# Will this change to a Trainium2 kernel pass its check?

The kernel runs 3 model parts in a row (wan, longf, mobilellm) on the 8 cores of one Trainium2 chip. It is written with Tile and Bass and kept as a source tree under src/, which a build step joins into one file. The check builds it, runs it in the instruction-level simulator with the race detector on, and compares the outputs with a reference. The source before the change passes.

## The change

~~~diff
--- a/src/common/order.py
+++ b/src/common/order.py
@@ -5,10 +5,12 @@
 def chain(*stages):
     for s in stages:
         yield from s
-def first(n, stage):
-    for _ in range(n):
-        next(stage, None)
-        yield
+def play(*steps):
+    for stage, n in steps:
+        if n is None:
+            drain(stage)
+        for _ in range(n or 0):
+            next(stage, None)
 def along(main, *lanes):
     owed = [0.0] * len(lanes)
     for step, _ in enumerate(main):
--- a/src/common/residual.py
+++ b/src/common/residual.py
@@ -1,20 +1,22 @@
 LAG = 3
 def share_and_add(ctx, name, part_buf, recv_buf, chunks, product, finish, ahead, add):
-    net, lines, sent = ctx.net, ctx.net.pair_lines(chunks), []
+    net, lines, sent, late = ctx.net, ctx.net.pair_lines(chunks), [], None
+    def send(c, ps):
+        part, recv = ctx.arena.next(part_buf), ctx.arena.next(recv_buf)
+        finish(c, part, ps)
+        sent.append((recv, net.swap(f"{name}.{c}", recv, part, lines[c])))
+        ahead(c, part)
     def join(c):
         recv, t = sent[c]
         net.land(t, ctx.nc.vector)
         add(c, recv)
         net.retire(f"{name}.{c}", ctx.nc.vector)
-    for c in range(chunks):
-        part, recv = ctx.arena.next(part_buf), ctx.arena.next(recv_buf)
-        finish(c, part, product(c))
-        sent.append((recv, net.swap(f"{name}.{c}", recv, part, lines[c])))
-        ahead(c, part)
-        if c >= LAG:
-            join(c - LAG)
-        yield
-    for c in range(max(0, chunks - LAG), chunks):
-        join(c)
+    for c in range(chunks + 1 + LAG):
+        ps = product(c) if c < chunks else None
+        if late is not None:
+            send(c - 1, late)
+        late = ps
+        if c > LAG:
+            join(c - LAG - 1)
         yield
 
--- a/src/wan/attention.py
+++ b/src/wan/attention.py
@@ -27,7 +27,10 @@
         if j == 0:
             out[g] = ctx.banks.take(AV, (128, 4, 128), F32)
         accumulate(nc, out[g][:, j, :], [(v[:, 128 * i:128 * i + 128], pT[u][:, b, :]) for b, v in enumerate(values)])
+    def keep(u):
+        t, i = divmod(u, HEADS)
         if i in (3, 5):
-            nc.vector.tensor_add(mix[t][:, 4 * g:4 * g + j + 1, :], out[g][:, 0:j + 1, :], wide(vec.col("b_v", 4 * g, j + 1), 128))
-    yield from pipeline(2 * HEADS, (0, scores), (1, weights), (2, turn), (3, sums))
+            g, n = i // 4, i % 4 + 1
+            nc.vector.tensor_add(mix[t][:, 4 * g:4 * g + n, :], out[g][:, 0:n, :], wide(vec.col("b_v", 4 * g, n), 128))
+    yield from pipeline(2 * HEADS, (0, scores), (1, weights), (2, turn), (4, keep), (3, sums))
 
--- a/src/wan/cross.py
+++ b/src/wan/cross.py
@@ -4,26 +4,35 @@
 from src.common.tables import LN_EXP
 from src.common.types import ACT, ALU, AXIS, F32
 from src.common.vectors import wide
-from src.wan.config import KT
-from src.wan.proj import query_scale, row_sums
+from src.wan.config import HEADS, KT
+from src.wan.proj import query_scale
 S, TR, AV, ACC = (4, 5, 6, 7), (3,), (2,), (0, 1)
 def queries(ctx, t, xb, cq, stat, stat_in):
     nc, a, vec = ctx.nc, ctx.arena, ctx.vecs["wan"]
-    sq = a.next("csq")
-    for g, n in ((0, 4), (1, 2)):
-        ps = ctx.banks.take(ACC, (128, n, 128), F32)
+    sq, ps = a.next("csq"), {}
+    def products(g, n):
+        ps[g] = ctx.banks.take(ACC, (128, n, 128), F32)
         for j in range(n):
             i = 4 * g + j
             w = ctx.stream.get(f"w_cq.{i // 3}", shape=(12, 384))
             at = 128 * (i % 3)
-            accumulate(nc, ps[:, j, :], [(w[:, k, at:at + 128], xb[:, k, :]) for k in range(KT)])
-            if j == 1 and g == 0:
-                yield
+            accumulate(nc, ps[g][:, j, :], [(w[:, k, at:at + 128], xb[:, k, :]) for k in range(KT)])
+    def keep(g, n):
         rows = slice(4 * g, 4 * g + n)
-        nc.vector.tensor_add(cq[:, rows, :], ps[:], wide(vec.col("b_cq", 4 * g, n), 128))
+        nc.vector.tensor_add(cq[:, rows, :], ps[g][:], wide(vec.col("b_cq", 4 * g, n), 128))
         nc.scalar.activation(sq[:, rows, :], cq[:, rows, :], ACT.Square)
-        yield
-    ctx.sums[t] = row_sums(ctx, ACC, f"cq{t}", sq, stat, stat_in, [slice(0, 128)])
+    products(0, 4)
+    yield
+    products(1, 2)
+    keep(0, 4)
+    yield
+    keep(1, 2)
+    yield
+    ps = ctx.banks.take(ACC, (128, 1), F32)
+    accumulate(nc, ps[:], [(sq[:, i, :], ctx.consts.ones[:, 0:1]) for i in range(HEADS)])
+    yield
+    nc.vector.tensor_copy(stat[:], ps[:])
+    ctx.sums[t] = ctx.net.swap(f"cq{t}", stat_in, stat)
     yield
 def attend(ctx, t, cq, stat, stat_in, rc, mix):
     nc, a, vec = ctx.nc, ctx.arena, ctx.vecs["wan"]
@@ -32,9 +41,12 @@
         ps[u], st[u] = ctx.banks.take(S, (128, 2, 256), F32), a.next("st")
         for j in range(2):
             nc.tensor.matmul(ps[u][:, j, :], cq[:, 2 * u + j, :], ck[:, 2 * u + j, :], start=True, stop=True)
+    yield
+    for u in range(3):
         nc.vector.tensor_reduce(st[u][:, 0:2], ps[u][:], axis=AXIS.X, op=ALU.max, negate=True)
     yield
     query_scale(ctx, f"cq{t}", ctx.sums[t], stat, stat_in, rc)
+    yield
     def weights(u):
         p[u] = a.next("p")
         nc.vector.tensor_scalar(st[u][:, 2:4], st[u][:, 0:2], rc[:], None, op0=ALU.mult)
@@ -55,8 +67,9 @@
         for j in range(2):
             i = 2 * u + j
             accumulate(nc, out[g][:, i - 4 * g, :], [(cv[:, b, 128 * i:128 * i + 128], pT[u][:, 2 * j + b, :]) for b in range(2)])
+    def keep(u):
         if u:
-            n = 4 if u == 1 else 2
+            g, n = u // 2, 4 if u == 1 else 2
             nc.vector.tensor_add(mix[:, 4 * g:4 * g + n, :], out[g][:, 0:n, :], wide(vec.col("b_cv", 4 * g, n), 128))
-    yield from pipeline(3, (0, weights), (1, turn), (2, sums))
+    yield from pipeline(3, (0, weights), (1, turn), (3, keep), (2, sums))
 
--- a/src/wan/ffn.py
+++ b/src/wan/ffn.py
@@ -13,8 +13,8 @@
     h = a["h2T"]
     ps = ctx.banks.take((3,), (128, 128), F32)
     column_sums(ctx, ps[:], [xb[:, k, :] for k in range(KT)])
+    yield
     nc.scalar.mul(mean[:], ps[:], 1.0 / D)
-    yield
     for c in range(3):
         rows = slice(4 * c, 4 * c + 4)
         nc.vector.tensor_sub(cen[:, rows, :], res[:, rows, :], mean[:].unsqueeze(1).broadcast_to([128, 4, 128]))
@@ -22,6 +22,7 @@
     yield
     ps = ctx.banks.take((3,), (128, 128), F32)
     column_sums(ctx, ps[:], [sq[:, k, :] for k in range(KT)])
+    yield
     rsqrt(ctx, rstd[:], ps[:], D, EPS)
     yield
     for c in range(3):
@@ -29,7 +30,7 @@
         nc.vector.tensor_mul(cen[:, rows, :], cen[:, rows, :], rstd[:].unsqueeze(1).broadcast_to([128, 4, 128]))
         for k in range(4 * c, 4 * c + 4):
             nc.vector.tensor_scalar(h[:, t, k, :], cen[:, k, :], a["mod_plus"][:, 1, k:k + 1], mod(ctx, 3, k), op0=ALU.mult, op1=ALU.add)
-    yield
+        yield
 def up(ctx, tiles, t=None):
     nc, vec, hid, h = ctx.nc, ctx.vecs["wan"], ctx.arena["hid"], ctx.arena["h2T"]
     for m in tiles:
--- a/src/wan/layer.py
+++ b/src/wan/layer.py
@@ -1,4 +1,4 @@
-from src.common.order import along, chain, drain
+from src.common.order import drain, play
 from src.wan import attention, cross, ffn, ln1, mod, proj, reduce, source, start
 from src.wan.config import HEADS, T
 from src.wan.proj import TURN
@@ -8,8 +8,9 @@
     ctx.stream.ahead(3)
     start.source_vectors(ctx)
     start.vectors(ctx)
+    ctx.stream.ahead(4)
     start.memory_rows(ctx)
-    ctx.stream.ahead(6)
+    ctx.stream.ahead(3)
     start.more_vectors(ctx)
     fetch_more()
     ctx.consts.cast()
@@ -27,8 +28,6 @@
     sent = mod.post(ctx)
     start.products(ctx)
     start.source_products(ctx)
-    drain(start.memory(ctx), source.project(ctx))
-    ctx.source_sent = source.send(ctx)
     start.rotary(ctx)
     ln1.residual(ctx, 1, res[1])
     mod.land(ctx, sent)
@@ -67,6 +66,10 @@
     ctx.q_sums = proj.row_sums(ctx, TURN, "q", sq, a["qstat"], a["qstat_in"], [slice(0, 128), slice(128, 256)])
     ctx.arrivals = [*ctx.net.forward(ctx.k_sent), *ctx.net.forward(ctx.v_sent)]
     yield
+def source_positions(ctx):
+    yield from start.memory(ctx)
+    yield from source.project(ctx)
+    ctx.source_sent = source.send(ctx)
 def before_attention(ctx, res):
     proj.query_scale(ctx, "q", ctx.q_sums, ctx.arena["qstat"], ctx.arena["qstat_in"], ctx.arena["rq"])
     ctx.vecs["wan"].turn(TURN)
@@ -80,30 +83,32 @@
     a, net, nc = ctx.arena, ctx.net, ctx.nc
     ctx.k_in, ctx.v_in, ctx.sums = [a.next("k_in") for _ in range(3)], [a.next("v_in") for _ in range(3)], {}
     res = begin(ctx, fetch_more)
-    k = keys(ctx)
-    for _ in range(HEADS + 2):
-        next(k)
-    drain(along(values(ctx), (k, 0, 1)), queries(ctx))
-    drain(before_attention(ctx, res), prepare)
-    ctx.stream.hold(net, ctx.arrivals[-1])
+    k, v, pieces = keys(ctx), values(ctx), before_attention(ctx, res)
+    play((k, HEADS + 2), (v, 2), (k, None), (v, None), (queries(ctx), None), (source_positions(ctx), None), (pieces, None), (prepare, None))
     for t in ctx.arrivals:
         net.land(t, nc.tensor)
     k_tiles = [a["k_own"], *ctx.k_in]
     v_rows = [v[:, t, :] for v in (a["v_own"], *ctx.v_in) for t in range(2)]
     mix, xb, cq, stat, stat_in, rc = ([a.next(n) for _ in range(2)] for n in ("mixT", "xb", "cqT", "cstat", "cstat_in", "rc"))
+    look = attention.attend(ctx, k_tiles, v_rows, mix)
     out = [reduce.attention_out(ctx, t, "w_o", mix[t], res[t], xb[t], 2, "in_o") for t in range(2)]
     query = [cross.queries(ctx, t, xb[t], cq[t], stat[t], stat_in[t]) for t in range(2)]
-    drain(along(attention.attend(ctx, k_tiles, v_rows, mix), (out[0], 9, 1)))
+    play((look, 10), (out[0], 1), (look, 1), (out[0], 1), (look, 1), (out[0], 1), (look, 1), (out[0], 1), (look, 1),
+         (out[0], 1), (look, 1), (out[0], 1), (look, None), (out[0], 1), (query[0], 1))
     for name in ("k_near", "k_far", "k_hop", "v_near", "v_far", "v_hop"):
         net.retire(name, nc.tensor)
     mix2, xb2 = [a.next("mixT") for _ in range(2)], [a.next("xb") for _ in range(2)]
     seek = [cross.attend(ctx, t, cq[t], stat[t], stat_in[t], rc[t], mix2[t]) for t in range(2)]
     out2 = [reduce.attention_out(ctx, t, "w_co", mix2[t], res[t], xb2[t], None, "in_co") for t in range(2)]
-    drain(query[0], along(seek[0], (chain(reduce.add_bias(ctx, res[0], 2), out[1]), 0, 1)))
-    drain(along(out2[0], (chain(query[1], reduce.add_bias(ctx, res[1], 2)), 2, 1)))
-    drain(along(seek[1], (ffn.norm(ctx, 0, res[0], xb2[0]), 0, 1)))
-    drain(along(out2[1], (ffn.up(ctx, range(0, 9), 0), 2, 1.5)))
-    drain(along(ffn.norm(ctx, 1, res[1], xb2[1]), (reduce.add_bias(ctx, res[0], 1), 0, 1)), ffn.up(ctx, range(0, 9), 1),
-          reduce.add_bias(ctx, res[1], 1), ffn.up(ctx, range(9, 18)))
+    norm = [ffn.norm(ctx, t, res[t], xb2[t]) for t in range(2)]
+    play((query[0], 1), (out[1], 1), (query[0], 2), (out[1], 1), (query[0], 1), (out[1], 1), (seek[0], 1), (out[1], 1), (seek[0], 3),
+         (out[1], 1), (seek[0], 1), (out[1], 1), (seek[0], 1), (out[1], 1), (query[1], 1), (seek[0], 1), (query[1], 2), (seek[0], None),
+         (reduce.add_bias(ctx, res[0], 2), None), (out2[0], 1), (query[1], 1), (out2[0], 1), (query[1], 1), (out2[0], 1), (seek[1], 1), (out2[0], 1),
+         (seek[1], 3), (out2[0], 1), (seek[1], 1), (out2[0], 1), (seek[1], 1), (out2[0], 1), (norm[0], 1), (seek[1], 1), (norm[0], 1),
+         (seek[1], None), (reduce.add_bias(ctx, res[1], 2), None), (out2[1], 1), (norm[0], 2), (out2[1], 1), (norm[0], 1), (out2[1], 1), (norm[0], 1), (out2[1], 1),
+         (norm[0], 1))
+    up = [ffn.up(ctx, range(18), t) for t in range(2)]
+    play((up[0], 3), (out2[1], 1), (up[0], 1), (out2[1], 1), (up[0], 1), (out2[1], 1), (norm[1], 1), (up[0], 1), (norm[1], 1),
+         (reduce.add_bias(ctx, res[0], 1), None), (up[0], 1), (norm[1], 1), (up[0], 1), (norm[1], None), (up[0], None), (reduce.add_bias(ctx, res[1], 1), None), (up[1], None))
     drain(ffn.down(ctx, res, half_done))
 
--- a/src/wan/plan.py
+++ b/src/wan/plan.py
@@ -10,23 +10,23 @@
         Buf("b_vrows", (16, 128), BF16, s, s), Buf("b_vcols", (128, 16), F32, s, s),
         Buf("e_vrows", (24, 128), BF16, s, "w_mod"), Buf("e_vcols", (128, 24), F32, s, "w_q"),
         Buf("w_vrows", (96, 128), BF16, s, "w_mem"), Buf("w_vcols", (128, 96), F32, s, "w_down"),
-        Buf("s_vrows", (8, 128), BF16, s, "w_mod"), Buf("s_vcols", (128, 8), F32, s, "w_mod"),
-        Buf("bg", (128, 12), F32, s, "w_q"), Buf("gg", (128, 2), F32, s, "w_mod"), Buf("bg_source", (128, 2), F32, s, "w_mod"),
+        Buf("s_vrows", (8, 128), BF16, s, "w_mod"), Buf("s_vcols", (128, 8), F32, s, "w_mem"),
+        Buf("bg", (128, 12), F32, s, "w_q"), Buf("gg", (128, 2), F32, s, "w_mem"), Buf("bg_source", (128, 2), F32, s, "w_mem"),
         Buf("mod_own", (128, 9), F32, s, "w_mod"), Buf("mod_rows", (9, 128), F32, s, "w_mod"),
         Buf("mods_rows", (72, 128), F32, s, "w_mod"), Buf("mods", (128, 72), F32, s, "w_down"),
         Buf("mod_plus", (128, 2, KT), F32, s, "w_up"), Buf("mod_bias", (128, 3, KT), F32, s, "w_down"),
         Buf("x_rows", (128, 2, 1536), BF16, s, "w_mod"), Buf("n_rows", (128, 2, 1536), BF16, s, "w_mod"),
         Buf("bn", (128, 2, 3, 6), F32, s, s), Buf("mv", (128, 2, 2), F32, s, s),
         Buf("nT", (128, 2, KT, 128), BF16, s, "w_mod"),
-        Buf("mem_rows", (128, 2, 1536), BF16, s, "w_mod"), Buf("memT", (128, KT, MEM), BF16, s, "w_mod"),
-        Buf("ck_part", (128, 2, MEM), BF16, s, "w_q"), Buf("cv_part", (128, 2, 192), BF16, s, "w_q"),
-        Buf("ck_sq", (128, 2, MEM), BF16, s, "w_mod"), Buf("ck_sum", (1, MEM), F32, s, "w_q"), Buf("ck_sums", (8, MEM), F32, s, "w_mem"),
+        Buf("mem_rows", (128, 2, 1536), BF16, s, "w_mem"), Buf("memT", (128, KT, MEM), BF16, "w_q", "w_mem"),
+        Buf("ck_part", (128, 2, MEM), BF16, "w_mem", "w_mem"), Buf("cv_part", (128, 2, 192), BF16, "w_mem", "w_mem"),
+        Buf("ck_sq", (128, 2, MEM), BF16, "w_mem", "w_mem"), Buf("ck_sum", (1, MEM), F32, "w_mem", "w_mem"), Buf("ck_sums", (8, MEM), F32, s, "w_mem"),
         Buf("xres", (128, KT, 128), F32, s, "w_down", copies=2),
         Buf("hT", (128, 2, KT, 128), BF16, "w_mod", "w_q"),
         Buf("cs_rows", (128, 2, 2, 64), BF16, s, "w_mod"), Buf("cs_twice", (128, 2, 2, 128), BF16, s, "w_mod"),
         Buf("cosT", (128, T), F32, s, "w_q"), Buf("sinT", (128, T), F32, s, "w_q"),
-        Buf("xg", (128, 2, T), BF16, "w_kv", "w_mem", copies=3), Buf("sq", (128, 6, T), BF16, "w_kv", "w_mem", copies=2),
-        Buf("t1", (128, 2, T), F32, "w_kv", "w_mem", copies=2), Buf("t3", (128, 2, T), F32, "w_kv", "w_mem", copies=3),
+        Buf("xg", (128, 2, T), BF16, "w_kv", "w_q", copies=2), Buf("sq", (128, 6, T), BF16, "w_kv", "w_q"),
+        Buf("t1", (128, 2, T), F32, "w_kv", "w_q", copies=2), Buf("t3", (128, 2, T), F32, "w_kv", "w_kv", copies=3),
         Buf("kstat", (128, T), F32, "w_kv", "w_q"), Buf("kstat_in", (128, T), F32, s, "w_kv"),
         Buf("rk", (128, T), F32, "w_kv", "w_mem", copies=2),
         Buf("qstat", (128, 2), F32, s, "w_down"), Buf("qstat_in", (128, 2), F32, s, "w_down"), Buf("rq", (128, 2), F32, s, "w_down"),
@@ -60,11 +60,11 @@
         out.append(Load(f"{w}.{c}", ((0, 128, (12, n)), None, tall(ins["wan_" + w], slice(384 * c, 384 * c + n)))))
     for c in range(3):
         tall12("w_mod", c)
-    out.append(Load("w_ckv", ((0, 128, (12, 192)), None, tall(ins["wan_w_ck"], slice(0, 192))),
-                    ((12 * 192, 128, (12, 192)), None, tall(ins["wan_w_cv"], slice(0, 192)))))
     for w in ("w_k", "w_v", "w_q"):
         for c in range(2):
             tall12(w, c)
+    out.append(Load("w_ckv", ((0, 128, (12, 192)), None, tall(ins["wan_w_ck"], slice(0, 192))),
+                    ((12 * 192, 128, (12, 192)), None, tall(ins["wan_w_cv"], slice(0, 192)))))
     for w in ("w_o", "w_cq", "w_co"):
         for c in range(2):
             if w == "w_cq":
~~~

## Review

Which files make up src/, so that the arena and the banks can be located?

~~~text
$ wc -l src/*
    1 src/NAME
  206 src/build.py
   60 src/common/arena.py
   39 src/common/consts.py
   15 src/common/context.py
   99 src/common/exchange.py
    5 src/common/fetch.py
   16 src/common/layernorm.py
    6 src/common/matmul.py
   19 src/common/norms.py
   29 src/common/order.py
    7 src/common/rank0.py
   19 src/common/residual.py
   27 src/common/softmax.py
   43 src/common/stream.py
    9 src/common/tables.py
    9 src/common/transpose.py
    6 src/common/types.py
   28 src/common/vectors.py
   35 src/longf/attention.py
   10 src/longf/config.py
   21 src/longf/handover.py
   19 src/longf/layer.py
   19 src/longf/output.py
   36 src/longf/plan.py
   30 src/longf/qkv.py
    7 src/longf/specs.py
   24 src/longf/start.py
   49 src/longf/sublayer.py
   11 src/main.py
   35 src/mobilellm/attention.py
   10 src/mobilellm/config.py
   37 src/mobilellm/handover.py
   36 src/mobilellm/layer.py
   44 src/mobilellm/plan.py
   39 src/mobilellm/qkv.py
    6 src/mobilellm/specs.py
   24 src/mobilellm/start.py
   70 src/mobilellm/sublayer.py
   50 src/schedule.py
   32 src/wan/attention.py
   11 src/wan/config.py
   61 src/wan/cross.py
   78 src/wan/ffn.py
  108 src/wan/layer.py
   24 src/wan/ln1.py
   50 src/wan/mod.py
   19 src/wan/output.py
   81 src/wan/plan.py
   67 src/wan/proj.py
   33 src/wan/reduce.py
   52 src/wan/source.py
   12 src/wan/specs.py
   48 src/wan/start.py
 1931 total
~~~

The listing shows src/common/arena.py with 60 lines. How does the arena place buffers over the lifetimes given in Buf, and what checks overlap?

~~~text
$ cat -n src/common/arena.py | sed -n '1,60p'
1	from dataclasses import dataclass
2	from concourse import bass, mybir
3	BANK = 2048
4	LIMIT = 212_800
5	@dataclass(frozen=True)
6	class Buf:
7	    name: str
8	    shape: tuple
9	    dtype: object
10	    first: str
11	    last: str
12	    copies: int = 1
13	    @property
14	    def slot_bytes(self):
15	        n = 1
16	        for d in self.shape[1:]:
17	            n *= d
18	        return -(-n * mybir.dt.size(self.dtype) // 32) * 32
19	    @property
20	    def bytes(self):
21	        return self.slot_bytes * self.copies
22	def place(bufs, stages):
23	    at = {s: i for i, s in enumerate(stages)}
24	    span = {b.name: (at[b.first], at[b.last]) for b in bufs}
25	    placed = {}
26	    for b in sorted(bufs, key=lambda b: -b.bytes * (1 + span[b.name][1] - span[b.name][0])):
27	        lo, hi = span[b.name]
28	        assert lo <= hi, b.name
29	        taken = sorted((placed[o.name], placed[o.name] + o.bytes) for o in bufs
30	                       if o.name in placed and span[o.name][0] <= hi and lo <= span[o.name][1])
31	        off = 0
32	        for a, z in taken:
33	            if off + b.bytes <= a:
34	                break
35	            off = max(off, z)
36	        assert off + b.bytes <= LIMIT, f"SBUF plan: no room for {b.name}"
37	        placed[b.name] = off
38	    return placed
39	class Arena:
40	    def __init__(self, pool, bufs, stages):
41	        self.pool, self.bufs = pool, {b.name: b for b in bufs}
42	        assert len(self.bufs) == len(bufs), "two buffers of one name"
43	        self.offsets, self.made, self.turn = place(bufs, stages), {}, {}
44	    def __getitem__(self, name):
45	        if name not in self.made:
46	            self.made[name] = self.next(name)
47	        return self.made[name]
48	    def next(self, name):
49	        b = self.bufs[name]
50	        turn = self.turn[name] = self.turn.get(name, -1) + 1
51	        off = self.offsets[name] + b.slot_bytes * (turn % b.copies)
52	        return self.pool.tile(list(b.shape), b.dtype, name=f"{name}_{turn}", offset=off)
53	class Banks:
54	    def __init__(self, pool):
55	        self.pool, self.turn, self.count = pool, {}, 0
56	    def take(self, ring, shape, dtype):
57	        turn = self.turn[ring] = self.turn.get(ring, -1) + 1
58	        self.count += 1
59	        bank = ring[turn % len(ring)]
60	        return self.pool.tile(list(shape), dtype, name=f"ps{self.count}", offset=bank * BANK)
~~~

The listing shows src/wan/layer.py with 108 lines. In what order did begin in the old layer run its pieces?

~~~text
$ cat -n src/wan/layer.py | sed -n '1,80p'
1	from src.common.order import along, chain, drain
2	from src.wan import attention, cross, ffn, ln1, mod, proj, reduce, source, start
3	from src.wan.config import HEADS, T
4	from src.wan.proj import TURN
5	def begin(ctx, fetch_more):
6	    a = ctx.arena
7	    start.inputs(ctx)
8	    ctx.stream.ahead(3)
9	    start.source_vectors(ctx)
10	    start.vectors(ctx)
11	    start.memory_rows(ctx)
12	    ctx.stream.ahead(6)
13	    start.more_vectors(ctx)
14	    fetch_more()
15	    ctx.consts.cast()
16	    mod.activate(ctx)
17	    for t in range(2):
18	        ln1.stats(ctx, t)
19	    mod.condition(ctx)
20	    part = mod.own_part(ctx)
21	    for t in range(2):
22	        ln1.normalize(ctx, t)
23	        next(part)
24	    res = [a.next("xres") for _ in range(2)]
25	    ln1.residual(ctx, 0, res[0])
26	    drain(part)
27	    sent = mod.post(ctx)
28	    start.products(ctx)
29	    start.source_products(ctx)
30	    drain(start.memory(ctx), source.project(ctx))
31	    ctx.source_sent = source.send(ctx)
32	    start.rotary(ctx)
33	    ln1.residual(ctx, 1, res[1])
34	    mod.land(ctx, sent)
35	    ln1.modulate(ctx)
36	    return res
37	def keys(ctx):
38	    a, nc, vec = ctx.arena, ctx.nc, ctx.vecs["early"]
39	    sq, sums = a.next("sq"), []
40	    def done(j, xg):
41	        t3 = a.next("t3")
42	        proj.rope(ctx, xg, lambda t1, t2: nc.vector.tensor_add(t3[:], t1[:], t2[:]))
43	        sums.append(t3)
44	    yield from proj.heads(ctx, "w_k", lambda k: a["hT"][:, :, k, :], lambda i: vec.col("g_kn", i), lambda i: a["bg"][:, 6 + i:7 + i],
45	                          lambda i: vec.col("b_k", i), sq, done)
46	    t = proj.post_key_sums(ctx, "kstat", sq, "kstat", "kstat_in")
47	    yield
48	    rk = a.next("rk")
49	    proj.key_scale(ctx, "kstat", t, "kstat", "kstat_in", rk)
50	    wide = rk[:].unsqueeze(1).broadcast_to([128, 2, T])
51	    for j in range(3):
52	        nc.vector.tensor_mul(a["k_own"][:, 2 * j:2 * j + 2, :], sums[j][:], wide)
53	    ctx.k_sent = ctx.net.gather("k", *ctx.k_in, a["k_own"])
54	    yield
55	def values(ctx):
56	    a = ctx.arena
57	    yield from proj.values(ctx, "w_v", lambda t, k: a["hT"][:, t, k, :], a["v_own"])
58	    ctx.v_sent = ctx.net.gather("v", *ctx.v_in, a["v_own"])
59	    yield
60	def queries(ctx):
61	    a, nc, vec = ctx.arena, ctx.nc, ctx.vecs["early"]
62	    sq = a.next("sq")
63	    def done(j, xg):
64	        proj.rope(ctx, xg, lambda t1, t2: nc.vector.tensor_add(a["qT"][:, 2 * j:2 * j + 2, :], t1[:], t2[:]))
65	    yield from proj.heads(ctx, "w_q", lambda k: a["hT"][:, :, k, :], lambda i: vec.col("g_qn", i), lambda i: a["bg"][:, i:i + 1],
66	                          lambda i: vec.col("b_q", i), sq, done)
67	    ctx.q_sums = proj.row_sums(ctx, TURN, "q", sq, a["qstat"], a["qstat_in"], [slice(0, 128), slice(128, 256)])
68	    ctx.arrivals = [*ctx.net.forward(ctx.k_sent), *ctx.net.forward(ctx.v_sent)]
69	    yield
70	def before_attention(ctx, res):
71	    proj.query_scale(ctx, "q", ctx.q_sums, ctx.arena["qstat"], ctx.arena["qstat_in"], ctx.arena["rq"])
72	    ctx.vecs["wan"].turn(TURN)
73	    yield
74	    yield from source.finish(ctx, ctx.source_sent)
75	    ctx.net.retire("source", ctx.nc.vector)
76	    mod.biases(ctx)
77	    for r in res:
78	        yield from reduce.add_bias(ctx, r, 0)
79	def run(ctx, fetch_more, prepare, half_done):
80	    a, net, nc = ctx.arena, ctx.net, ctx.nc
~~~

The change rewrites the steps of cross.queries and cross.attend. Which bank rings and tile turns does src/wan/cross.py have in the old form?

~~~text
$ cat -n src/wan/cross.py | sed -n '1,61p'
1	from src.common.matmul import accumulate
2	from src.common.order import pipeline
3	from src.common.softmax import flip
4	from src.common.tables import LN_EXP
5	from src.common.types import ACT, ALU, AXIS, F32
6	from src.common.vectors import wide
7	from src.wan.config import KT
8	from src.wan.proj import query_scale, row_sums
9	S, TR, AV, ACC = (4, 5, 6, 7), (3,), (2,), (0, 1)
10	def queries(ctx, t, xb, cq, stat, stat_in):
11	    nc, a, vec = ctx.nc, ctx.arena, ctx.vecs["wan"]
12	    sq = a.next("csq")
13	    for g, n in ((0, 4), (1, 2)):
14	        ps = ctx.banks.take(ACC, (128, n, 128), F32)
15	        for j in range(n):
16	            i = 4 * g + j
17	            w = ctx.stream.get(f"w_cq.{i // 3}", shape=(12, 384))
18	            at = 128 * (i % 3)
19	            accumulate(nc, ps[:, j, :], [(w[:, k, at:at + 128], xb[:, k, :]) for k in range(KT)])
20	            if j == 1 and g == 0:
21	                yield
22	        rows = slice(4 * g, 4 * g + n)
23	        nc.vector.tensor_add(cq[:, rows, :], ps[:], wide(vec.col("b_cq", 4 * g, n), 128))
24	        nc.scalar.activation(sq[:, rows, :], cq[:, rows, :], ACT.Square)
25	        yield
26	    ctx.sums[t] = row_sums(ctx, ACC, f"cq{t}", sq, stat, stat_in, [slice(0, 128)])
27	    yield
28	def attend(ctx, t, cq, stat, stat_in, rc, mix):
29	    nc, a, vec = ctx.nc, ctx.arena, ctx.vecs["wan"]
30	    ck, cv, ps, p, pT, st, out = a["ck"], a["cv"], {}, {}, {}, {}, {}
31	    for u in range(3):
32	        ps[u], st[u] = ctx.banks.take(S, (128, 2, 256), F32), a.next("st")
33	        for j in range(2):
34	            nc.tensor.matmul(ps[u][:, j, :], cq[:, 2 * u + j, :], ck[:, 2 * u + j, :], start=True, stop=True)
35	        nc.vector.tensor_reduce(st[u][:, 0:2], ps[u][:], axis=AXIS.X, op=ALU.max, negate=True)
36	    yield
37	    query_scale(ctx, f"cq{t}", ctx.sums[t], stat, stat_in, rc)
38	    def weights(u):
39	        p[u] = a.next("p")
40	        nc.vector.tensor_scalar(st[u][:, 2:4], st[u][:, 0:2], rc[:], None, op0=ALU.mult)
41	        ctx.tables.use(LN_EXP)
42	        for j in range(2):
43	            nc.scalar.activation(p[u][:, 256 * j:256 * j + 256], ps[u][:, j, :], ACT.Exp, bias=st[u][:, 2 + j:3 + j], scale=rc[:], accum_out=st[u][:, 4 + j:5 + j])
44	    def turn(u):
45	        nc.vector.reciprocal(st[u][:, 6:8], st[u][:, 4:6])
46	        for j in range(2):
47	            part = p[u][:, 256 * j:256 * j + 256]
48	            nc.vector.tensor_scalar(part, part, st[u][:, 6 + j:7 + j], None, op0=ALU.mult)
49	        pT[u] = a.next("pT")
50	        flip(ctx, TR, p[u][:, 0:512], [(128 * b, 128) for b in range(4)], pT[u][:, 0:4, :], nc.vector.tensor_copy)
51	    def sums(u):
52	        g = u // 2
53	        if u != 1:
54	            out[g] = ctx.banks.take(AV, (128, 4, 128), F32)
55	        for j in range(2):
56	            i = 2 * u + j
57	            accumulate(nc, out[g][:, i - 4 * g, :], [(cv[:, b, 128 * i:128 * i + 128], pT[u][:, 2 * j + b, :]) for b in range(2)])
58	        if u:
59	            n = 4 if u == 1 else 2
60	            nc.vector.tensor_add(mix[:, 4 * g:4 * g + n, :], out[g][:, 0:n, :], wide(vec.col("b_cv", 4 * g, n), 128))
61	    yield from pipeline(3, (0, weights), (1, turn), (2, sums))
~~~

The change delays finish behind the next product in share_and_add. Which banks and tiles do the product and the finish in src/wan/reduce.py use?

~~~text
$ cat -n src/wan/reduce.py | sed -n '1,33p'
1	from src.common.matmul import accumulate
2	from src.common.residual import share_and_add
3	from src.common.types import F32
4	from src.common.vectors import wide
5	from src.wan.mod import mod
6	ACC = (0, 1)
7	def attention_out(ctx, t, weight, mix, res, xb, scale, recv):
8	    nc, xa = ctx.nc, {}
9	    def product(c):
10	        ps = ctx.banks.take(ACC, (128, 4, 128), F32)
11	        for j in range(4):
12	            m = 4 * c + j
13	            w, at = ctx.stream.get(f"{weight}.{m // 6}", shape=(6, 768)), 128 * (m % 6)
14	            accumulate(nc, ps[:, j, :], [(w[:, i, at:at + 128], mix[:, i, :]) for i in range(6)])
15	        return ps
16	    def finish(c, part, ps):
17	        if scale is None:
18	            nc.scalar.copy(part[:], ps[:])
19	        else:
20	            nc.vector.tensor_mul(part[:], ps[:], wide(mod(ctx, scale, 4 * c, 4), 128))
21	    def ahead(c, part):
22	        xa[c] = ctx.arena.next("xa")
23	        nc.gpsimd.tensor_add(xa[c][:], res[:, 4 * c:4 * c + 4, :], part[:])
24	    def add(c, got):
25	        nc.vector.tensor_add(xb[:, 4 * c:4 * c + 4, :], xa[c][:], got[:])
26	        nc.gpsimd.tensor_add(res[:, 4 * c:4 * c + 4, :], xa[c][:], got[:])
27	    yield from share_and_add(ctx, f"{weight}{t}", "part", recv, 3, product, finish, ahead, add)
28	def add_bias(ctx, res, row):
29	    nc, bias = ctx.nc, ctx.arena["mod_bias"]
30	    for c in range(3):
31	        rows = res[:, 4 * c:4 * c + 4, :]
32	        nc.gpsimd.tensor_add(rows, rows, wide(bias[:, row, 4 * c:4 * c + 4], 128))
33	    yield
~~~

The change shifts the yields of ffn.norm and the calls of ffn.up. Which tiles and banks do these and ffn.down use?

~~~text
$ cat -n src/wan/ffn.py | sed -n '1,78p'
1	from src.common.matmul import accumulate, parts
2	from src.common.norms import column_sums, rsqrt
3	from src.common.residual import share_and_add
4	from src.common.tables import GELU
5	from src.common.types import ACT, ALU, F32
6	from src.common.vectors import wide
7	from src.wan.config import D, EPS, FF_OWN, KT, T, UP_TILES
8	from src.wan.mod import mod
9	ACC = (0, 1, 2, 3, 4, 5, 6, 7)
10	def norm(ctx, t, res, xb):
11	    nc, a = ctx.nc, ctx.arena
12	    mean, rstd, cen, sq = (a.next(n) for n in ("mean", "rstd", "cen", "sq2"))
13	    h = a["h2T"]
14	    ps = ctx.banks.take((3,), (128, 128), F32)
15	    column_sums(ctx, ps[:], [xb[:, k, :] for k in range(KT)])
16	    nc.scalar.mul(mean[:], ps[:], 1.0 / D)
17	    yield
18	    for c in range(3):
19	        rows = slice(4 * c, 4 * c + 4)
20	        nc.vector.tensor_sub(cen[:, rows, :], res[:, rows, :], mean[:].unsqueeze(1).broadcast_to([128, 4, 128]))
21	        nc.scalar.activation(sq[:, rows, :], cen[:, rows, :], ACT.Square)
22	    yield
23	    ps = ctx.banks.take((3,), (128, 128), F32)
24	    column_sums(ctx, ps[:], [sq[:, k, :] for k in range(KT)])
25	    rsqrt(ctx, rstd[:], ps[:], D, EPS)
26	    yield
27	    for c in range(3):
28	        rows = slice(4 * c, 4 * c + 4)
29	        nc.vector.tensor_mul(cen[:, rows, :], cen[:, rows, :], rstd[:].unsqueeze(1).broadcast_to([128, 4, 128]))
30	        for k in range(4 * c, 4 * c + 4):
31	            nc.vector.tensor_scalar(h[:, t, k, :], cen[:, k, :], a["mod_plus"][:, 1, k:k + 1], mod(ctx, 3, k), op0=ALU.mult, op1=ALU.add)
32	    yield
33	def up(ctx, tiles, t=None):
34	    nc, vec, hid, h = ctx.nc, ctx.vecs["wan"], ctx.arena["hid"], ctx.arena["h2T"]
35	    for m in tiles:
36	        n = min(384, FF_OWN - 384 * (m // 3))
37	        w = ctx.stream.get(f"w_up.{m // 3}", shape=(12, n))
38	        at, size = 128 * (m % 3), min(128, FF_OWN - 128 * m)
39	        if t is None:
40	            ps = ctx.banks.take(ACC, (128, T), F32)
41	            out, dst = parts(ps[:size], 2), hid[:size, m, :]
42	            accumulate(nc, out, [(w[:, k, at:at + size], h[:, :, k, :]) for k in range(KT)])
43	        else:
44	            ps = ctx.banks.take(ACC, (128, 128), F32)
45	            dst = hid[:size, m, 128 * t:128 * t + 128]
46	            accumulate(nc, ps[:size], [(w[:, k, at:at + size], h[:, t, k, :]) for k in range(KT)])
47	        ctx.tables.use(GELU)
48	        nc.scalar.activation(dst, ps[:size], ACT.Gelu_apprx_tanh, bias=vec.col("b_up", m)[:size])
49	        yield
50	def down(ctx, res, half_done):
51	    nc, a, hid, out = ctx.nc, ctx.arena, ctx.arena["hid"], ctx.arena["x3T"]
52	    def product(c):
53	        slot = f"w_down.{c}"
54	        w, last = ctx.stream.get(slot, shape=(17, 256)), ctx.stream.get(slot, 17 * 256, 64, (256,))
55	        ps = ctx.banks.take(ACC, (128, 2, T), F32)
56	        for j in range(2):
57	            at = 128 * j
58	            accumulate(nc, ps[:, j, :], [(w[:, k, at:at + 128], hid[:, k, :]) for k in range(UP_TILES - 1)]
59	                       + [(last[:, at:at + 128], hid[0:64, UP_TILES - 1, :])])
60	        return ps
61	    def finish(c, part, ps):
62	        nc.vector.tensor_mul(_pair(part), ps[:], wide(mod(ctx, 5, 2 * c, 2), T))
63	    def ahead(c, part):
64	        for t in range(2):
65	            rows = res[t][:, 2 * c:2 * c + 2, :]
66	            nc.gpsimd.tensor_add(rows, rows, _pair(part)[:, :, 128 * t:128 * t + 128])
67	    def add(c, got):
68	        for t in range(2):
69	            tok = slice(128 * t, 128 * t + 128)
70	            nc.vector.tensor_add(out[:, 2 * c:2 * c + 2, tok], res[t][:, 2 * c:2 * c + 2, :], _pair(got)[:, :, tok])
71	        if c < 3:
72	            for m in (2 * c, 2 * c + 1):
73	                nc.gpsimd.tensor_copy(a["x3b"][:, :, m, :], out[:, m, :].rearrange("p (b t) -> p b t", t=32))
74	        if c == 2:
75	            half_done()
76	    yield from share_and_add(ctx, "w_down", "part", "in_down", 6, product, finish, ahead, add)
77	def _pair(part):
78	    return part[:].rearrange("p a b -> p (a b)").rearrange("p (m t) -> p m t", m=2)
~~~

The steps show three PSUM tiles open on ring (0, 1) when out[1] takes its second product: its own first product, the row sums of query[0], and the new one. Which pages of docs/ explain manual offsets, the order in which the scheduler issues instructions, and slot waits?

~~~text
$ grep -rnE 'offset=N|manual_schedule|slot wait|slot_wait|offset tile|placed at|same bytes' docs
(library or docs, not printed)
~~~

The listing shows src/schedule.py with 50 lines. How does the Wan layer join the other layers, and what are prepare and fetch_more?

~~~text
$ cat -n src/schedule.py | sed -n '1,50p'
1	from src.common import consts
2	from src.common.arena import Arena, Banks
3	from src.common.context import Ctx
4	from src.common.exchange import Net
5	from src.common.order import chain, drain
6	from src.common.rank0 import store
7	from src.common.stream import Stream, ring_buf
8	from src.common.tables import Tables
9	from src.common.types import BF16
10	from src.longf import handover as longf_handover
11	from src.longf import layer as longf
12	from src.longf import output as longf_output
13	from src.longf import plan as longf_plan
14	from src.longf import start as longf_start
15	from src.mobilellm import handover as mobilellm_handover
16	from src.mobilellm import layer as mobilellm
17	from src.mobilellm import plan as mobilellm_plan
18	from src.mobilellm import start as mobilellm_start
19	from src.wan import layer as wan
20	from src.wan import output as wan_output
21	from src.wan import plan as wan_plan
22	def run(tc, ins, outs, sbuf, psum):
23	    nc = tc.nc
24	    stages = wan_plan.STAGES + longf_plan.STAGES + mobilellm_plan.STAGES
25	    arena = Arena(sbuf, [ring_buf(stages), *consts.bufs(stages), *wan_plan.bufs(), *longf_plan.bufs(stages[0]), *mobilellm_plan.bufs(stages[0])], stages)
26	    ctx = Ctx(nc, tc, ins, outs, arena, Banks(psum))
27	    ctx.net, ctx.rank, ctx.tables = Net(tc), nc.partition_id(), Tables(nc)
28	    ctx.stream = Stream(tc, arena, wan_plan.loads(ins) + longf_plan.loads(ins) + mobilellm_plan.loads(ins))
29	    holds = [nc.dram_tensor(f"y{i}_hold", shape, BF16) for i, shape in enumerate(([1024, 1536], [640, 768]))]
30	    with tc.manual_schedule():
31	        ctx.consts = consts.Consts(ctx)
32	        handed = []
33	        wan.run(ctx, lambda: (longf_start.fetches(ctx), mobilellm_start.fetches(ctx)),
34	                chain(longf.prepare(ctx), mobilellm.prepare(ctx)), lambda: handed.append(longf_handover.send(ctx)))
35	        drain(wan_output.rows(ctx))
36	        y0 = wan_output.send(ctx, holds[0])
37	        longf.run(ctx, handed[0])
38	        longf_output.rows(ctx)
39	        h = mobilellm_handover.columns(ctx)
40	        mobilellm_handover.rows(ctx)
41	        y1 = longf_output.send(ctx, holds[1])
42	        def stores():
43	            ctx.stream.ahead(99)
44	            for i, t in enumerate((y0, y1)):
45	                ctx.net.land(t, nc.sync)
46	                store(ctx, outs[i][:, :], holds[i][:, :])
47	        mobilellm.run(ctx, h, stores)
48	        mobilellm.store_rows(ctx)
49	    for name in list(ctx.net.open):
50	        ctx.net.retire(name, nc.sync)
~~~

src/schedule.py line 30 puts the layers under manual_schedule without an engine list. The grep pointed to docs/trainium-docs/programming-models/02-tile.md lines 48 and 62. What does Tile do when an overlapping tile is written before the last reader of the older one is issued?

~~~text
$ cat -n docs/trainium-docs/programming-models/02-tile.md | sed -n '44,72p'
(library or docs, not printed)
~~~

The grep pointed to docs/trainium-docs/programming-models/02-tile.md line 184 for manual schedule. When does a manual region block at a wait on a later instruction?

~~~text
$ cat -n docs/trainium-docs/programming-models/02-tile.md | sed -n '182,212p'
(library or docs, not printed)
~~~

The Tile page says, for tiles placed with offset=, that Tile holds back the first write to a tile until every use of earlier-written tiles that share its bytes is over. For a manual region it says that the written order has to be able to run: the compile ends in a deadlock when an instruction wants a pool slot whose release comes only from an instruction written later on its own engine. On banks (0, 1) the second product of out[1] thus waits on the finish of its first product, on another engine. norm[1] holds bank 3 across steps of up[0], which takes the eight-bank ring. Which takes on that ring come before ffn.up?

~~~text
$ grep -rnE 'RING|\.turn\(|def (prepare|run|turn|rows_to_cols)|banks\.take\(ring|for k0 in' src
src/wan/proj.py:48:    ps = ctx.banks.take(ring, (128, len(tokens)), F32)
src/wan/cross.py:44:    def turn(u):
src/wan/output.py:6:    for k0 in (0, 6):
src/wan/layer.py:72:    ctx.vecs["wan"].turn(TURN)
src/wan/layer.py:79:def run(ctx, fetch_more, prepare, half_done):
src/wan/start.py:5:RING = (4, 5, 6, 7)
src/wan/start.py:23:    v.turn(RING)
src/wan/start.py:27:    v.turn(RING)
src/wan/start.py:39:            rows_to_cols(ctx, RING, twice[:, i, t, :], 1, lambda k0, n, ps: nc.vector.tensor_copy(out[:, 128 * t:128 * t + 128], ps[:, 0, :]))
src/wan/start.py:47:        rows_to_cols(ctx, RING, a["mem_rows"][:, t], KT, lambda k0, n, ps: nc.scalar.copy(cols[:, k0:k0 + n, :], ps[:, :, :]), 6)
src/wan/mod.py:6:RING = (4, 5, 6, 7)
src/wan/mod.py:9:    ps = ctx.banks.take(RING, (128, 12), BF16)
src/wan/mod.py:12:    ctx.vecs["b_mod"].turn(RING)
src/wan/attention.py:20:    def turn(u):
src/wan/ln1.py:6:RING = (4, 5, 6, 7)
src/wan/ln1.py:13:    rows_to_cols(ctx, RING, n[:, t], KT, lambda k0, m, ps: nc.vector.tensor_copy(nT[:, t, k0:k0 + m, :], ps[:, :, :]), 6)
src/wan/ln1.py:16:    rows_to_cols(ctx, RING, ctx.arena["x_rows"][:, t], KT, lambda k0, m, ps: nc.scalar.copy(res[:, k0:k0 + m, :], ps[:, :, :]), 6)
src/mobilellm/layer.py:6:RING = (0, 1, 2, 3, 4, 5, 6, 7)
src/mobilellm/layer.py:7:def prepare(ctx):
src/mobilellm/layer.py:8:    ctx.vecs["mobilellm"].turn((4, 5, 6, 7))
src/mobilellm/layer.py:23:def run(ctx, h, stores):
src/mobilellm/layer.py:24:    sent = qkv.project(ctx, h, RING)
src/mobilellm/sublayer.py:8:RING = (0, 1, 2, 3)
src/mobilellm/sublayer.py:17:        ps = ctx.banks.take(RING, (T, 384), F32)
src/mobilellm/sublayer.py:60:        ps = ctx.banks.take(RING, (T, 384), F32)
src/mobilellm/attention.py:19:    def turn(h):
src/mobilellm/qkv.py:19:    ps_b, ps_a = ctx.banks.take(ring, (T, 448), F32), ctx.banks.take(ring, (T, 512), F32)
src/mobilellm/qkv.py:27:    ps = ctx.banks.take(ring, (128, 6, T), BF16)
src/schedule.py:22:def run(tc, ins, outs, sbuf, psum):
src/common/transpose.py:2:def rows_to_cols(ctx, ring, rows, tiles, emit, per_bank=8):
src/common/transpose.py:4:    for k0 in range(0, tiles, per_bank):
src/common/transpose.py:6:        ps = ctx.banks.take(ring, (128, n, p), BF16)
src/common/vectors.py:19:    def turn(self, ring):
src/common/vectors.py:21:        ps = self.ctx.banks.take(ring, (128, 128), BF16)
src/common/layernorm.py:5:    ps = ctx.banks.take(ring, (128, t), F32)
src/common/layernorm.py:12:    ps = ctx.banks.take(ring, (128, t), F32)
src/common/softmax.py:19:    ps = ctx.banks.take(ring, (128, len(blocks), m), BF16)
src/longf/layer.py:3:RING = (0, 1, 2, 3, 4, 5, 6, 7)
src/longf/layer.py:4:def prepare(ctx):
src/longf/layer.py:5:    ctx.vecs["longf"].turn((4, 5, 6, 7))
(48 lines in all)
~~~

The list for src/longf was cut after line 5 of src/longf/layer.py. Does prepare in src/longf/layer.py take the eight-bank ring before ffn.up does?

~~~text
$ cat -n src/longf/layer.py | sed -n '1,19p'
1	from src.common.order import drain
2	from src.longf import attention, handover, output, qkv, start, sublayer
3	RING = (0, 1, 2, 3, 4, 5, 6, 7)
4	def prepare(ctx):
5	    ctx.vecs["longf"].turn((4, 5, 6, 7))
6	    start.mask(ctx)
7	    yield
8	    ctx.nc.gpsimd.memset(ctx.arena["l_q"][:], 0.0)
9	    yield
10	def run(ctx, sent):
11	    handover.receive(ctx, sent)
12	    qkv.project(ctx, RING)
13	    qkv.halo(ctx)
14	    ctx.net.retire("l_in", ctx.nc.tensor)
15	    drain(attention.attend(ctx))
16	    ctx.net.retire("l_k", ctx.nc.tensor)
17	    ctx.net.retire("l_v", ctx.nc.tensor)
18	    x1 = sublayer.attention_out(ctx, ctx.arena["l_mix"])
19	    sublayer.feed_forward(ctx, x1)
~~~

Lines 4 to 9 of src/longf/layer.py take no bank on the eight-bank ring, so ffn.up starts at bank 0. The hazards weighed include PSUM banks held across steps, shorter arena spans and SBUF space. Does the changed kernel pass the check with all of them?

## Verdict

1. Under manual_schedule without an engine list, as here, each engine keeps the written order inside the region. Tile makes a first write wait for the last use of older tiles on its bytes; a cycle with one engine's order would deadlock.
2. Ring (0, 1): after out[1] takes its first product and query[0] its sums, the second product needs the first product's bank. finish (reduce.py:20) frees it on vector, with no later tensor work ahead of it. out2[0] beside query[1] is alike, on scalar.
3. Bank 3: the flip of seek[1] waits for scalar.mul of norm[0], with nothing on scalar between. norm[1] holds bank 3 over tiles 5 and 7 of up[0]. prepare shows no take on that ring, so they likely use banks 5 and 7, and the Gelu does not close a cycle.
4. Bank 2: each keep precedes the sums that takes the bank again.
5. Seven steps finish each out; every add_bias lies outside the span from ahead to join.
6. Arena: t3 is read before queries write w_q buffers; keys finish with sq before queries. ck_part is retired before attention.
7. Space was not summed for the later layers and stays open; likely it fits.

Forecast: passes.

## The check

~~~text
tile_stack_wan_longf_mobilellm.py: 52 modules, 1804 lines
Relative error of output 0 in the simulator: 2.441e-03
Relative error of output 1 in the simulator: 4.992e-03
Relative error of output 2 in the simulator: 5.871e-03
1 passed
~~~

## What the pass rests on

The changed kernel passed, which does not show why. Norm[1] now leaves its first sums in bank 3 across tile 5 of up[0], and its second sums there across tile 7. This patch moves bank 3 to position 5 of the ring of src/wan/ffn.py. Does the build then refuse a cycle between tensor and scalar?

The choice guarded is that tile 5 of up[0] takes bank 5. Norm[1] writes sums to bank 3 and yields before nc.scalar.mul reads them. With bank 3 at position 5 of ACC, the products of tile 5 must wait for that mul. The mul is written on the scalar engine after the Gelu of tile 5, and the Gelu waits for those products. Both engines keep the written order, so Tile's scheduler should find a cycle and refuse the kernel.

~~~diff
--- a/src/wan/ffn.py
+++ b/src/wan/ffn.py
@@ -6,7 +6,7 @@
 from src.common.vectors import wide
 from src.wan.config import D, EPS, FF_OWN, KT, T, UP_TILES
 from src.wan.mod import mod
-ACC = (0, 1, 2, 3, 4, 5, 6, 7)
+ACC = (0, 1, 2, 4, 5, 3, 6, 7)
 def norm(ctx, t, res, xb):
     nc, a = ctx.nc, ctx.arena
     mean, rstd, cen, sq = (a.next(n) for n in ("mean", "rstd", "cen", "sq2"))
~~~

The build should stop with "Deadlock detected!" before any core runs: the PSUM tile of up[0] tile 5 would wait for the bank 3 sums of norm[1], whose scalar.mul stands behind the Gelu of tile 5.

~~~text
tile_stack_wan_longf_mobilellm.py: 52 modules, 1804 lines
E   concourse.bass_interp.DeadlockException: Deadlock detected!
E   Tile ps127_13269 (needed by I-13270, InstMatmult from src/common/matmul.py:4) is waiting for a slot of tag 'offset=6144 bytes=2048 bufs=1 align_bytes=32' of pool 'banks' (bufs=1); all of that tag's slots are held by ps126_13256.
E   If the tiles on a line above must be live at the same time, raise bufs= for their tag or give some of them another tag.
E   If tiles on the same bytes must be live at the same time, give one of them other bytes, for example with offset= or a larger ring window.
Core 0 deadlocked waiting for tile slot ps127_13269 (space=PSUM, bytes=262144, tag=Some("offset=6144 bytes=2048 bufs=1 align_bytes=32_banks_98")) in I-13270
(cores stuck: [0]; every core's waits and its program are in check.log)
1 failed
~~~

## Why

In src/wan/ffn.py the changed norm yields between column_sums into bank 3 and the nc.scalar.mul that reads them; src/wan/layer.py runs tile 5 of up[0] in that gap of norm[1]. With ACC in its listed order that tile likely takes bank 5, and the kernel passed. With bank 3 at position 5 the build stopped: ps127_13269 waited for offset 6144, 3 times 2048, held by ps126_13256. The products waited for the mul, written on scalar after the Gelu that needs those products. That run bears out the bank choice; no run isolates the arena spans or the other moved steps. Across these versions, the build held where no up tile took bank 3 between the first sums of norm[1] and their mul, and failed where one did, with its Gelu written before that mul.

Read before the verdict: src/common/arena.py:1-60, src/wan/layer.py:1-80, src/wan/cross.py:1-61, src/wan/reduce.py:1-33, src/wan/ffn.py:1-78, src/schedule.py:1-50, docs/trainium-docs/programming-models/02-tile.md:44-72, docs/trainium-docs/programming-models/02-tile.md:182-212, src/longf/layer.py:1-19.
